# Will this change to a Trainium2 kernel pass its check?

The kernel runs 3 model parts in a row (gemma1b, dsv2, olmo1) on the 8 cores of one Trainium2 chip. It is written with Tile and Bass and kept as a source tree under src/, which a build step joins into one file. The check builds it, runs it in the instruction-level simulator with the race detector on, and compares the outputs with a reference. The source before the change passes.

## The change

~~~diff
--- a/src/common/exchange.py
+++ b/src/common/exchange.py
@@ -2,7 +2,7 @@
 from concourse.libnrt import get_dma_mask_from_physical, logical_to_physical_core_id, PhysicalAddress
 CHIP = [list(range(8))]
 class Round:
-    OPEN = 3
+    OPEN = 5
     def __init__(self, tc, into):
         self.tc, self.into, self.open = tc, into, []
     def __enter__(self):
--- a/src/dsv2/attn_out.py
+++ b/src/dsv2/attn_out.py
@@ -7,9 +7,9 @@
     a, z = (FIRST, OWN) if second else (0, FIRST)
     t = z - a
     parts, n = ((m.sums0, m.sums1), SPLIT) if second else ((m.sumsx,), TILES)
-    sq, out, root = (m.sqb, m.h2b, m.rsb) if second else (m.sqa, m.h2a, m.rsa)
-    banks, total = ((b[7], b[5]), b[6]) if second else ((b[0],), b[1])
-    uses = [*parts, m.x1, sq, root, out, m.y0a, c.ident, c.ones, c.gain, c.eps, total, *banks] + [m.hall2a, m.ha] * second
+    sq, outs, root = (m.sqb, (m.h2b0, m.h2b1), m.rsb) if second else (m.sqa, (m.h2a,), m.rsa)
+    banks, total = ((b[2], b[4]), b[5]) if second else ((b[0],), b[1])
+    uses = [*parts, m.x1, sq, root, *outs, m.y0a, c.ident, c.ones, c.gain, c.eps, total, *banks] + [m.hall2a, m.ha] * second
     with lanes.section("dsv2.attn_out", uses) as s:
         pe, act, dve = s.pe, s.act, s.dve
         s.warm()
@@ -28,8 +28,7 @@
             squared.append(act.up(norms.squares(nc, sq[:, tiles, :], m.x1[:, tiles, a:z])))
             nc.vector.wait_ge(dve.sem, x1)
             gains = norms.over_tokens(gain(c, "dsv2_g_m")[:, tiles], t)
-            sent = dve.up(nc.vector.tensor_tensor(out[:, tiles, :], m.x1[:, tiles, a:z], gains, ALU.mult))
-        s.free(dve, sent, out)
+            s.free(dve, dve.up(nc.vector.tensor_tensor(outs[i][:], m.x1[:, tiles, a:z], gains, ALU.mult)), outs[i])
         if second:
             s.free(dve, ffn_pack(nc, s, m), m.ha)
         for k in range(TILES):
--- a/src/dsv2/ffn.py
+++ b/src/dsv2/ffn.py
@@ -59,10 +59,9 @@
 def pack(nc, s, m):
     return s.dve.up(nc.vector.tensor_copy(m.ha[:].rearrange("p n (c t) -> p c n t", c=8), m.hall2a[:]))
 def pack_more(env, m):
-    for half, out in enumerate((m.hb0, m.hb1)):
-        with env.lanes.section("dsv2.pack_more", [m.hall2b, out]) as s:
-            tiles = slice(SPLIT * half, SPLIT * half + SPLIT)
-            s.dve.up(env.nc.vector.tensor_copy(out[:].rearrange("p n (c t) -> p c n t", c=8), m.hall2b[:, :, tiles, :]))
+    for arrived, out in ((m.hall2b0, m.hb0), (m.hall2b1, m.hb1)):
+        with env.lanes.section("dsv2.pack_more", [arrived, out]) as s:
+            s.dve.up(env.nc.vector.tensor_copy(out[:].rearrange("p n (c t) -> p c n t", c=8), arrived[:]))
 def lift_piece(env, m, first, last, split=0):
     nc, banks = env.nc, env.banks[:6] if split else env.banks[5 : 5 + min(3, last - first)]
     with env.lanes.section("dsv2.lift", [m.hb0, m.hb1, m.gate0, m.gate1, m.up0, m.up1, m.rootsb, m.act, m.hidb, *banks]) as s:
--- a/src/dsv2/plan.py
+++ b/src/dsv2/plan.py
@@ -46,13 +46,15 @@
     "sums1": (A + 27712, [128, 8, 8, 26], BF16),
     "x1": (A + 32480, [128, 16, 32], F32),
     "h2a": (A + 16352, [128, 16, 6], BF16),
-    "h2b": (A + 16544, [128, 16, 26], BF16),
+    "h2b0": (A + 16544, [128, 8, 26], BF16),
+    "h2b1": (A + 16960, [128, 8, 26], BF16),
     "rsa": (A + 13280, [128, 6], F32),
     "rsb": (A + 13312, [128, 26], F32),
     "rootsa": (CONST + 6112, [128, 8, 6], F32),
     "rootsb": (CONST + 2592, [128, 8, 26], F32),
     "hall2a": (A + 3328, [128, 8, 16, 6], BF16),
-    "hall2b": (A + 4864, [128, 8, 16, 26], BF16),
+    "hall2b0": (A + 4864, [128, 8, 8, 26], BF16),
+    "hall2b1": (A + 8192, [128, 8, 8, 26], BF16),
     "ha": (A + 17504, [128, 16, 48], BF16),
     "hb0": (A + 37088, [128, 8, 208], BF16),
     "hb1": (A + 40416, [128, 8, 208], BF16),
--- a/src/gemma1b/plan.py
+++ b/src/gemma1b/plan.py
@@ -65,7 +65,7 @@
     "partb": (A, [128, 8, 9, 16], BF16),
     "sumsa0": (A + 20544, [128, 8, 5, 32], BF16),
     "sumsa1": (A + 23104, [128, 8, 4, 32], BF16),
-    "sumsb": (A + 49792, [128, 8, 9, 16], BF16),
+    "sumsb": (W + 140800, [128, 8, 9, 16], BF16),
     "fold": (A + 11520, [128, 9, 32], F32),
     "fsq": (A + 12672, [128, 9, 32], BF16),
     "nat": (A + 20736, [128, 1152], BF16),
--- a/src/schedule.py
+++ b/src/schedule.py
@@ -112,7 +112,6 @@
         stream.gate()
         stream.batch(lifts[0])
         g_ffn.lift_waiting(env, g, 0, 1, 2)
-        warm.section(env, env.banks[7], 4)
         g_fold.start(env, g, 0)
         g_fold.start(env, g, 1)
         g_fold.finish(env, g, False, d.y0a)
@@ -140,7 +139,8 @@
     d_scores.run(env, d, g_ffn.lower_waiting(env, g))
 def dsv2_out(env, d, g, o):
     stream = env.stream
-    with Round(env.tc, [d.sumsx[:], d.sums0[:], d.sums1[:], d.hall2a[:], d.hall2b[:], g.sumsb[:], d.rootsa[:], d.rootsb[:]]) as r:
+    into = [d.sumsx[:], d.sums0[:], d.sums1[:], d.hall2a[:], d.hall2b0[:], d.hall2b1[:], d.rootsa[:], d.rootsb[:], g.sumsb[:]]
+    with Round(env.tc, into) as r:
         d_mix.start(env, d)
         r.scatter(0, d.partx[:])
         d_mix.products(env, d, 0)
@@ -150,12 +150,13 @@
         d_attn_out.run(env, d, False)
         r.gather(3, d.h2a[:])
         r.gather(6, d.rsa[:], "R p t -> S p R t")
+        d_attn_out.run(env, d, True)
+        r.gather(4, d.h2b0[:])
+        r.gather(5, d.h2b1[:])
+        r.gather(7, d.rsb[:], "R p t -> S p R t")
+        stream.sent(env.lanes)
         g_ffn.leave_lower(env, g)
-        r.scatter(5, g.partb[:])
-        d_attn_out.run(env, d, True)
-        r.gather(4, d.h2b[:])
-        r.gather(7, d.rsb[:], "R p t -> S p R t")
-        stream.sent(env.lanes)
+        r.scatter(8, g.partb[:])
         env.nc.scalar.preload_act_table_set(SILU)
         d_ffn.lift(env, d)
 def dsv2_ffn(env, d, g, o):
@@ -164,16 +165,10 @@
     stream.batch(*d_layer.lower_loads(env, d))
     more = o_layer.loads(env, o)
     stream.run((more["k"][:2], more["k"][2:]))
-    env.nc.scalar.preload_act_table_set(LOG_EXP)
-    warm.section(env, env.banks[7], 6)
-    g_fold.start(env, g)
     d_ffn.pack_more(env, d)
-    g_fold.finish(env, g, True, env.c.y0t)
-    env.nc.scalar.preload_act_table_set(SILU)
-    warm.section(env, env.banks[6], 4)
     d_ffn.lift_piece(env, d, 0, 3, split=SPLIT)
     d_ffn.lower(env, d)
-    g_output.rows(env, g)
+    g_fold.start(env, g)
 def settle(env, *last):
     env.nc.sync.clobber_nop([env.nc.sync.lower_ap(t[:]) for t in last])
 def tail(env, g, d, o, outs):
@@ -186,8 +181,6 @@
         env.stream.gate()
         more = o_layer.loads(env, o)
         env.stream.run((more["qkv"][:1], more["qkv"][1:]))
-        g_output.own(env, g, y0)
-        r.to_rank0(6, g.nat[:48, :], g_output.place(y0))
         d_ffn.lift_piece(env, d, 3, 6)
         nc.scalar.preload_act_table_set(LOG_EXP)
         d_fold.first(env, d)
@@ -200,8 +193,12 @@
         env.stream.run((more["v"][:2], more["v"][2:], more["wo"]))
         r.scatter(5, d.y1t[:, :, 0:6].rearrange("p (s n) t -> p s n t", s=8))
         o_scores.prepare(env, o)
+        g_fold.finish(env, g, True, env.c.y0t)
         for chunk in range(4):
             o_cache.run(env, o, chunk)
+        g_output.rows(env, g)
+        g_output.own(env, g, y0)
+        r.to_rank0(6, g.nat[:48, :], g_output.place(y0))
         d_ffn.lower_piece(env, d, 0, 4)
         o_token.run(env, o)
         d_ffn.lower_piece(env, d, 4, 9)
@@ -219,10 +216,10 @@
         r.to_rank0(7, d.nat0[:32, :], g_output.place(y1[0]))
         on_rank0(tc, lambda: d_output.store(env, y1, 0, outs[1]))
         d_fold.second(env, d, 1)
+        o_output.project(env, o)
+        r.to_rank0(9, o.y[:48, :], o_output.place(o.rows))
         d_output.rows(env, d, 1, outs[1], g_output.place)
         r.to_rank0(8, d.nat1[:32, :], g_output.place(y1[1]))
-        o_output.project(env, o)
-        r.to_rank0(9, o.y[:48, :], o_output.place(o.rows))
         o_output.store_own(env, o, outs[2])
         settle(env, d.sumsa, d.down, o.hall, o.mix, d.nat0, d.sumsb0, d.sumsb1, o.pt, o.p, o.new, o.st, o.s, o.hp, o.t, o.inv, o.vt, o.qr, o.prod,
                d.hidb, d.partb0, d.partb1, o.k0, o.k1, o.k2, o.k3, o.v0, o.v1, o.v2, o.v3, o.wq, o.wk, o.wv, *env.banks[:6])
~~~

## Review

The diff moves the Gemma fold, its rows and its output later in src/schedule.py, and moves g.sumsb to W + 140800 in src/gemma1b/plan.py. Which sections, loads and rounds stand between the new g_fold.start, g_fold.finish and g_output calls in the unchanged source of src/schedule.py?

~~~text
$ cat -n src/schedule.py | sed -n '136,215p'
136	        d_queries.turn(env, d)
137	        d_keys.rotary(env, d)
138	        d_keys.run(env, d)
139	    env.nc.gpsimd.tensor_copy(env.c.y0t[:, :, :OWN], d.y0a[:])
140	    d_scores.run(env, d, g_ffn.lower_waiting(env, g))
141	def dsv2_out(env, d, g, o):
142	    stream = env.stream
143	    with Round(env.tc, [d.sumsx[:], d.sums0[:], d.sums1[:], d.hall2a[:], d.hall2b[:], g.sumsb[:], d.rootsa[:], d.rootsb[:]]) as r:
144	        d_mix.start(env, d)
145	        r.scatter(0, d.partx[:])
146	        d_mix.products(env, d, 0)
147	        r.scatter(1, d.part0[:])
148	        d_mix.products(env, d, 1)
149	        r.scatter(2, d.part1[:])
150	        d_attn_out.run(env, d, False)
151	        r.gather(3, d.h2a[:])
152	        r.gather(6, d.rsa[:], "R p t -> S p R t")
153	        g_ffn.leave_lower(env, g)
154	        r.scatter(5, g.partb[:])
155	        d_attn_out.run(env, d, True)
156	        r.gather(4, d.h2b[:])
157	        r.gather(7, d.rsb[:], "R p t -> S p R t")
158	        stream.sent(env.lanes)
159	        env.nc.scalar.preload_act_table_set(SILU)
160	        d_ffn.lift(env, d)
161	def dsv2_ffn(env, d, g, o):
162	    stream = env.stream
163	    stream.gate()
164	    stream.batch(*d_layer.lower_loads(env, d))
165	    more = o_layer.loads(env, o)
166	    stream.run((more["k"][:2], more["k"][2:]))
167	    env.nc.scalar.preload_act_table_set(LOG_EXP)
168	    warm.section(env, env.banks[7], 6)
169	    g_fold.start(env, g)
170	    d_ffn.pack_more(env, d)
171	    g_fold.finish(env, g, True, env.c.y0t)
172	    env.nc.scalar.preload_act_table_set(SILU)
173	    warm.section(env, env.banks[6], 4)
174	    d_ffn.lift_piece(env, d, 0, 3, split=SPLIT)
175	    d_ffn.lower(env, d)
176	    g_output.rows(env, g)
177	def settle(env, *last):
178	    env.nc.sync.clobber_nop([env.nc.sync.lower_ap(t[:]) for t in last])
179	def tail(env, g, d, o, outs):
180	    nc, tc = env.nc, env.tc
181	    y0, y1 = g_output.buffer(env), d_output.buffers(env)
182	    into = [d.sumsa[:], o.hall[:], o.mixall[:], d.sumsb0[:], d.sumsb1[:], o.res[:], y0[:], y1[0][:], y1[1][:], o.rows[:], o.roots[:]]
183	    with Round(tc, into) as r:
184	        r.scatter(0, d.parta[:])
185	        env.stream.sent(env.lanes)
186	        env.stream.gate()
187	        more = o_layer.loads(env, o)
188	        env.stream.run((more["qkv"][:1], more["qkv"][1:]))
189	        g_output.own(env, g, y0)
190	        r.to_rank0(6, g.nat[:48, :], g_output.place(y0))
191	        d_ffn.lift_piece(env, d, 3, 6)
192	        nc.scalar.preload_act_table_set(LOG_EXP)
193	        d_fold.first(env, d)
194	        o_entry.start(env, o, d.y1t)
195	        r.gather(1, o.h[:])
196	        o_entry.finish(env, o)
197	        r.gather(10, o.rs[:], "R p t -> S p R t")
198	        env.stream.sent(env.lanes)
199	        env.stream.gate()
200	        env.stream.run((more["v"][:2], more["v"][2:], more["wo"]))
201	        r.scatter(5, d.y1t[:, :, 0:6].rearrange("p (s n) t -> p s n t", s=8))
202	        o_scores.prepare(env, o)
203	        for chunk in range(4):
204	            o_cache.run(env, o, chunk)
205	        d_ffn.lower_piece(env, d, 0, 4)
206	        o_token.run(env, o)
207	        d_ffn.lower_piece(env, d, 4, 9)
208	        r.scatter(3, d.partb0[:])
209	        d_ffn.lower_piece(env, d, 9, 14, o_scores.products(env, o, each=4))
210	        o_scores.weights(env, o)
211	        d_ffn.lower_piece(env, d, 14, 16)
212	        r.scatter(4, d.partb1[:])
213	        o_scores.flip(env, o)
214	        o_mix.run(env, o)
215	        r.gather(2, o.mix[:])
~~~

The lines show that the new g_fold.finish would follow o_scores.prepare and precede four o_cache.run chunks, and, with the diff, that dsv2_out's round gains a slot 8. From the OPEN hunk of src/common/exchange.py: what does OPEN bound, and which semaphore and wait does a slot number choose?

~~~text
$ cat -n src/common/exchange.py | sed -n '1,80p'
1	from concourse import mybir
2	from concourse.libnrt import get_dma_mask_from_physical, logical_to_physical_core_id, PhysicalAddress
3	CHIP = [list(range(8))]
4	class Round:
5	    OPEN = 3
6	    def __init__(self, tc, into):
7	        self.tc, self.into, self.open = tc, into, []
8	    def __enter__(self):
9	        self.ctx = self.tc.collective(replica_groups=CHIP, shared_outs=self.into, sems=2 * len(self.into))
10	        self.cc = self.ctx.__enter__()
11	        return self
12	    def __exit__(self, *exc):
13	        if exc[0] is None:
14	            self._end(0)
15	        return self.ctx.__exit__(*exc)
16	    def _end(self, but):
17	        while len(self.open) > but:
18	            sem, mine = self.open.pop(0)
19	            self.cc.wait_inc(sem, self.tc.nc.gpsimd.remote_dma_broadcast_local_sem_inc, acquire_for_writing=[mine], block_collective=True)
20	    def _send(self, i, mine, **how):
21	        self._end(self.OPEN)
22	        ended = self.cc.sems[len(self.into) + i]
23	        count = self.cc.remote_dma_broadcast_einops(self.into[i], mine, remote_sem=self.cc.sems[i], local_sem=ended, **how)
24	        self.open.append((ended, mine))
25	        self.cc.wait_inc(self.cc.sems[i], count, acquire=[self.into[i]])
26	    def gather(self, i, mine, pattern="R p n t -> S p R n t"):
27	        self._send(i, mine, repeat=pattern)
28	    def scatter(self, i, mine, pattern="R p S n t -> S p R n t"):
29	        self._send(i, mine, rearrange=pattern)
30	    def last_send(self):
31	        return self.cc.last_trigger
32	    def to_rank0(self, i, mine, place):
33	        tc, cc, every = self.tc, self.cc, self.into[i]
34	        for arm in tc.SwitchCoreId(engines=[mybir.EngineType.Pool], n=128):
35	            rank = arm.logical % 8
36	            if rank:
37	                pid, rid, mask = _route(arm, 0)
38	                cc.remote_dma(place(rank), mine, remote_sem=cc.sems[i], pid=pid, routing_id=rid, dma_engine_mask=mask)
39	            else:
40	                phys = [logical_to_physical_core_id(arm.logical + r, arm.node_id_4) for r in range(8)]
41	                total = sum(get_dma_mask_from_physical(p, phys[0]).bit_count() for p in phys[1:])
42	                cc.wait_inc(cc.sems[i], total, acquire=[every])
43	def _route(arm, rank):
44	    phys = logical_to_physical_core_id(arm.logical - arm.logical % 8 + rank, arm.node_id_4)
45	    to = PhysicalAddress.from_phys(phys, node_id=arm.node_id_4)
46	    return to.pnc, to.rid, get_dma_mask_from_physical(int(arm) % 128, phys)
47	def on_rank0(tc, body):
48	    for arm in tc.SwitchCoreId(engines=[mybir.EngineType.SP], n=128):
49	        if arm.logical % 8 == 0:
50	            body()
~~~

Those lines show that _send first ends the oldest sends down to OPEN and that only _end takes the source tile for writing; slot i uses sems[i] and sems[len(into)+i]. sumsb is now placed at W + 140800 and read late by g_fold. Which tiles of src/gemma1b/plan.py lie at that place, and what are partb, fold and nat?

~~~text
$ cat -n src/gemma1b/plan.py | sed -n '1,80p'
1	from src.common.arena import BF16, CONST, F32, WEIGHT as W, WORK as A
2	TABLE = {
3	    "wk0": (W, [128, 4, 256], BF16),
4	    "wk1": (W + 2048, [128, 5, 256], BF16),
5	    "wv": (W + 4608, [128, 9, 256], BF16),
6	    "wq": (W + 9216, [128, 9, 256], BF16),
7	    "wo": (W + 13824, [128, 2, 1152], BF16),
8	    "gate": (W + 22080, [128, 9, 864], BF16),
9	    "up0": (W + 37632, [128, 4, 864], BF16),
10	    "up1": (W + 44544, [128, 5, 864], BF16),
11	    "down": (W + 53184, [128, 7, 1152], BF16),
12	    "xo": (A, [128, 1152], BF16),
13	    "xt": (A + 2304, [128, 9, 48], F32),
14	    "sq": (A + 4032, [128, 9, 48], BF16),
15	    "xg": (A + 4896, [128, 9, 48], F32),
16	    "rs": (A + 49600, [128, 48], F32),
17	    "kprod": (A + 6624, [128, 4, 48], F32),
18	    "ksq": (A + 7392, [128, 2, 48], BF16),
19	    "krs": (A + 7584, [128, 48], F32),
20	    "kvo": (A + 7776, [128, 4, 48], BF16),
21	    "kvall": (A + 8160, [128, 8, 4, 48], BF16),
22	    "xgo": (A + 11232, [128, 9, 48], BF16),
23	    "xq": (W + 69312, [128, 2, 1152], BF16),
24	    "sqq": (W + 73920, [128, 9, 192], BF16),
25	    "xgq": (A + 20544, [128, 9, 192], BF16),
26	    "vt": (A + 47008, [128, 2, 384], BF16),
27	    "v": (A + 43168, [128, 3, 256], BF16),
28	    "qprod": (A + 15168, [128, 4, 192], F32),
29	    "qsq": (A + 18240, [128, 2, 192], BF16),
30	    "rq": (A + 19008, [128, 2], F32),
31	    "rs2": (A + 19072, [128, 48], F32),
32	    "pause": (W + 79744, [128, 1024], BF16),
33	    "qt": (A + 19776, [128, 2, 192], BF16),
34	    "sm": (A + 20544, [128, 2, 384], F32),
35	    "p": (A + 23616, [128, 2, 384], BF16),
36	    "qraw": (A + 25920, [128, 2, 192], F32),
37	    "kraw": (A + 27456, [128, 2, 48], F32),
38	    "pt": (A + 28224, [128, 3, 192], BF16),
39	    "st": (A + 29376, [128, 16], F32),
40	    "mix": (A + 29440, [128, 2, 192], BF16),
41	    "yhead0": (A + 15168, [128, 8, 5, 24], BF16),
42	    "yhead1": (A + 17088, [128, 8, 4, 24], BF16),
43	    "ysums0": (A + 49792, [128, 8, 5, 24], BF16),
44	    "ysums1": (A + 51712, [128, 8, 4, 24], BF16),
45	    "t": (A + 30208, [128, 9, 48], F32),
46	    "h2": (A + 31936, [128, 9, 32], BF16),
47	    "h2c": (A + 32512, [128, 9, 16], BF16),
48	    "x1": (A + 45280, [128, 9, 32], F32),
49	    "x1b": (CONST + 1920, [128, 9, 16], F32),
50	    "hall": (A + 32800, [128, 8, 9, 32], BF16),
51	    "hallc": (A + 37408, [128, 8, 9, 16], BF16),
52	    "roots": (A + 13280, [128, 8, 32], F32),
53	    "rootsc": (A + 14304, [128, 8, 16], F32),
54	    "eps2": (CONST + 2496, [128, 48], BF16),
55	    "root": (A + 14816, [128, 32], F32),
56	    "rootc": (A + 14944, [128, 16], F32),
57	    "xtg": (A + 20544, [128, 9, 48], F32),
58	    "ygg": (A + 22272, [128, 9, 48], F32),
59	    "gg": (A + 24000, [128, 9], F32),
60	    "act": (A, [128, 3, 256], F32),
61	    "hida": (A + 3072, [128, 7, 256], BF16),
62	    "hidb": (A + 52096, [128, 7, 128], BF16),
63	    "parta0": (A + 6912, [128, 8, 5, 32], BF16),
64	    "parta1": (A + 9472, [128, 8, 4, 32], BF16),
65	    "partb": (A, [128, 8, 9, 16], BF16),
66	    "sumsa0": (A + 20544, [128, 8, 5, 32], BF16),
67	    "sumsa1": (A + 23104, [128, 8, 4, 32], BF16),
68	    "sumsb": (A + 49792, [128, 8, 9, 16], BF16),
69	    "fold": (A + 11520, [128, 9, 32], F32),
70	    "fsq": (A + 12672, [128, 9, 32], BF16),
71	    "nat": (A + 20736, [128, 1152], BF16),
72	}
~~~

The move to W + 140800 in the src/gemma1b/plan.py hunk needs the same region compared in the other layers' plans. Which olmo1 tiles, with which offsets and shapes, can overlap the 2304 bytes of [8, 9, 16] BF16 from W + 140800?

~~~text
$ grep -rnE '\(|^[A-Z]|= ' src/olmo1/plan.py
2:TABLE = {
3:    **{f"k{i}": (W + 71424 + 6144 * i, [128, 24, 128], BF16) for i in range(4)},
4:    **{f"v{i}": (W + 46848 + 6144 * i, [128, 24, 128], BF16) for i in range(4)},
5:    "wq": (W + 96000, [128, 16, 256], BF16),
6:    "wk": (W + 104192, [128, 16, 256], BF16),
7:    "wv": (W + 138752, [128, 16, 256], BF16),
8:    "wo0": (W + 112384, [128, 8, 256], BF16),
9:    "wo1": (W + 146944, [128, 8, 256], BF16),
10:    "mean": (A + 3264, [128, 6], F32),
11:    "cen": (A + 2496, [128, 16, 6], F32),
12:    "sq": (A + 20320, [128, 16, 6], BF16),
13:    "rs": (A + 20704, [128, 6], F32),
14:    "roots": (CONST + 6304, [128, 8, 6], F32),
15:    "h": (A + 20512, [128, 16, 6], BF16),
16:    "hall": (A + 13280, [128, 8, 16, 6], BF16),
17:    "hp": (A + 17504, [128, 16, 48], BF16),
18:    "qk": (A + 14816, [128, 192], BF16),
19:    "turned": (A + 15200, [128, 192], F32),
20:    "qr": (A + 15968, [128, 192], BF16),
21:    "vt": (A + 16352, [128, 96], F32),
22:    "prod": (A + 16736, [128, 96], F32),
23:    "s": (A + 17120, [128, 96], F32),
24:    "st": (A + 17504, [128, 16], F32),
25:    "p": (A + 17568, [128, 128], BF16),
26:    "inv": (A + 17824, [128, 96], F32),
27:    "ps": (A + 11520, [128, 128], BF16),
28:    "pt": (A + 11776, [128, 2, 96], BF16),
29:    "new": (A + 18528, [128, 128], F32),
30:    "t": (A + 19040, [128, 96], F32),
31:    "mix": (A + 19424, [128, 2, 48], BF16),
32:    "mixall": (A + 52256, [128, 8, 2, 48], BF16),
33:    "res": (A + 30400, [128, 8, 2, 6], BF16),
34:    "yt": (A + 30592, [128, 96], BF16),
35:    "rows": (A + 7424, [128, 1792], BF16),
36:    "y": (A + 31296, [128, 256], BF16),
~~~

olmo1's wv fills W + 138752 to W + 146944 (16*256*2 = 8192), so it covers the new sumsb, W + 140800 to W + 143104. olmo1's ps and pt, A + 11520 to A + 12160, lie on gemma1b's fold from A + 11520. From the g_fold calls of the diff: which tiles do start and finish of src/gemma1b/fold.py read and write, and what survives between them?

~~~text
$ cat -n src/gemma1b/fold.py | sed -n '1,70p'
1	from src.common import ffn, norms
2	from src.common.consts import ALU, gain
3	from src.gemma1b.config import FIRST, OWN, SPLIT, TILES
4	PARTS = ((0, SPLIT), (SPLIT, TILES))
5	def _view(m, second):
6	    a, z = (FIRST, OWN) if second else (0, FIRST)
7	    return z - a, m.fsq[:, :, : z - a], m.fold[:, :, : z - a]
8	def start(env, m, part=None):
9	    nc, c, second = env.nc, env.c, part is None
10	    t, sq, yg = _view(m, second)
11	    (a, z), sums, bank = ((0, TILES), m.sumsb, env.banks[7]) if second else (PARTS[part], (m.sumsa0, m.sumsa1)[part], env.banks[7 - part])
12	    with env.lanes.section("gemma.fold", [sums, m.fold, m.fsq, c.ident, c.gain, bank]) as s:
13	        s.warm()
14	        full = ffn.fold(nc, s.pe, c.ident, bank[:, : (z - a) * t], lambda r: sums[:, r, :, :])
15	        y = bank[:, : (z - a) * t].rearrange("p (n t) -> p n t", n=z - a)
16	        nc.scalar.wait_ge(s.pe.sem, full)
17	        got = s.act.up(norms.squares(nc, sq[:, a:z, :], y))
18	        s.free(s.act, got, m.fsq)
19	        nc.vector.wait_ge(s.act.sem, got)
20	        s.dve.up(nc.vector.tensor_tensor(yg[:, a:z, :], y, norms.over_tokens(gain(c, "gemma1b_g_m2")[:, a:z], t), ALU.mult))
21	def finish(env, m, second, out):
22	    nc, c, bank = env.nc, env.c, env.banks[6 if second else 5]
23	    t, sq, yg = _view(m, second)
24	    x1 = m.x1b if second else m.x1
25	    eps2 = m.eps2[:, FIRST:] if second else m.eps2[:, :FIRST]
26	    with env.lanes.section("gemma.folded", [m.fold, m.fsq, m.rs2, m.eps2, x1, out, c.ident, c.ones, bank]) as s:
27	        s.warm()
28	        nc.tensor.matmul(bank[:, :t], c.ident[:, :], eps2, start=True, stop=False)
29	        for k in range(TILES):
30	            last = nc.tensor.matmul(bank[:, :t], c.ones[:, :], sq[:, k, :], start=False, stop=k == TILES - 1)
31	        root = norms.root(nc, s, m.rs2[:, :t], bank[:, :t], 0.0, (s.pe, s.pe.up(last)))
32	        nc.vector.wait_ge(s.act.sem, root)
33	        scaled = s.dve.up(nc.vector.tensor_tensor(yg, yg, norms.over_tiles(m.rs2[:, :t], TILES), ALU.mult))
34	        nc.vector.wait_ge(s.dve.sem, scaled)
35	        dst = out[:, :, FIRST:] if out is c.y0t else out[:]
36	        s.free(s.dve, s.dve.up(nc.vector.tensor_tensor(dst, yg, x1[:], ALU.add)), out)
37	        s.tick(s.dve)
~~~

The src/gemma1b/plan.py lines gave fold at A + 11520 with 9*32*4 = 1152 bytes and nat at A + 20736; olmo1's ps and pt overlap fold. From the o_scores.prepare call that the new g_fold.finish follows: which function of src/olmo1/scores.py writes ps or pt, and which tiles and banks does prepare take?

~~~text
$ cat -n src/olmo1/scores.py | sed -n '1,70p'
1	from concourse import mybir
2	from src.common.arena import half
3	from src.common.consts import ACT, ALU
4	from src.olmo1.config import CHUNK, HALF, PAIRS, SCALE, SEQS, cached
5	def products(env, m, each=3):
6	    nc, c, b = env.nc, env.c, env.banks
7	    keys = (m.k0, m.k1, m.k2, m.k3)
8	    def steps(s):
9	        for _ in range(12):
10	            yield
11	        nc.tensor.matmul(b[3][:PAIRS, 0:1], m.prod[:, :], c.ones32[:, :], start=True, stop=True)
12	        for pair in range(PAIRS):
13	            chunk, at = divmod(cached(pair), CHUNK)
14	            last = nc.tensor.matmul(b[0][:, pair : pair + 1], keys[chunk][:, at, :], m.qr[:, pair : pair + 1], start=True, stop=True)
15	            if pair % each == each - 1 and pair < PAIRS - 1:
16	                yield
17	        nc.vector.wait_ge(s.pe.sem, s.pe.up(last))
18	        copied = s.dve.up(nc.vector.tensor_copy(m.s[:], b[0][:, :PAIRS]))
19	        for _ in range(5):
20	            yield
21	        nc.tensor.wait_ge(s.dve.sem, copied)
22	        done = s.pe.up(nc.tensor.transpose(b[1][:PAIRS, :128], m.s[:, :], c.ident32[:, :]))
23	        s.free(s.pe, done, b[1], b[3])
24	    return (*keys, m.qr, m.s, m.prod, c.ident32, c.ones32, b[0], b[1], b[3]), steps
25	def weights(env, m):
26	    nc, b = env.nc, env.banks
27	    with env.lanes.section("olmo.weights", [m.st, m.p, m.ps, m.new, b[1], b[3]]) as s:
28	        act, dve = s.act, s.dve
29	        st = lambda i: m.st[:PAIRS, i : i + 1]
30	        a = dve.up(nc.vector.reduce_max(st(0), b[1][:PAIRS, :128], axis=mybir.AxisListType.X))
31	        nc.vector.wait_ge(dve.sem, a)
32	        a = dve.up(nc.vector.tensor_tensor(st(1), st(0), b[3][:PAIRS, 0:1], ALU.max))
33	        nc.vector.wait_ge(dve.sem, a)
34	        a = dve.up(nc.vector.tensor_scalar(st(2), st(1), -SCALE, None, ALU.mult))
35	        nc.scalar.wait_ge(dve.sem, a)
36	        act.up(nc.scalar.activation(m.p[:PAIRS, :], b[1][:PAIRS, :128], ACT.Exp, bias=st(2), scale=SCALE))
37	        e = act.up(nc.scalar.activation(st(3), b[3][:PAIRS, 0:1], ACT.Exp, bias=st(2), scale=SCALE))
38	        nc.vector.wait_ge(act.sem, e)
39	        dve.up(nc.vector.tensor_copy(m.ps[:PAIRS, HALF:], m.p[:PAIRS, :HALF]))
40	        dve.up(nc.vector.tensor_copy(m.ps[:PAIRS, :HALF], m.p[:PAIRS, HALF:]))
41	        dve.up(nc.vector.tensor_copy(m.new[:PAIRS, :], st(3).to_broadcast([PAIRS, 128])))
42	def prepare(env, m):
43	    env.nc.gpsimd.memset(m.pt[:], 0.0)
44	def flip(env, m):
45	    nc, c, b = env.nc, env.c, env.banks
46	    with env.lanes.section("olmo.flip", [m.p, m.ps, m.pt, m.new, c.ident, c.ident32, c.ones, b[2], b[4], b[6]]) as s:
47	        pe, act, dve = s.pe, s.act, s.dve
48	        flipped = pe.up(nc.tensor.transpose(half(b[2])[:, :PAIRS], m.p[:PAIRS, :], c.ident[:PAIRS, :PAIRS]))
49	        flopped = pe.up(nc.tensor.transpose(half(b[6])[:, :PAIRS], m.ps[:PAIRS, :], c.ident[:PAIRS, :PAIRS]))
50	        nc.tensor.matmul(b[4][:, :PAIRS], m.new[:PAIRS, :], c.ident32[:PAIRS, :PAIRS], start=True, stop=True)
51	        nc.vector.wait_ge(pe.sem, flipped)
52	        nc.scalar.wait_ge(pe.sem, flopped)
53	        for h in range(2):
54	            rows, cols = slice(64 * h, 64 * h + 64), slice(SEQS * h, SEQS * h + SEQS)
55	            plain = dve.up(nc.vector.tensor_copy(m.pt[rows, h, cols], half(b[2])[rows, cols]))
56	            other = act.up(nc.scalar.copy(m.pt[rows, 1 - h, cols], half(b[6])[rows, cols]))
57	        nc.tensor.wait_ge(dve.sem, plain)
58	        nc.tensor.wait_ge(act.sem, other)
59	        for j in range(2):
60	            last = nc.tensor.matmul(b[4][:, 128 : 128 + PAIRS], c.ones[:, :], m.pt[:, j, :], start=j == 0, stop=j == 1)
61	        pe.up(last)
~~~

The src/gemma1b/plan.py lines put fold at A + 11520 and fsq at A + 12672, which now live past more of the dsv2 work. From the src/dsv2/plan.py hunk: which dsv2 tiles lie on these bytes, on W + 140800, or on h2a, h2b0, h2b1, rsa and rsb, sources of dsv2_out's sends?

~~~text
$ cat -n src/dsv2/plan.py | sed -n '1,80p'
1	from src.common.arena import BF16, CONST, F32, WEIGHT as W, WORK as A
2	TABLE = {
3	    "wkv": (W + 69312, [128, 16, 576], BF16),
4	    "wq": (W + 87744, [128, 16, 384], BF16),
5	    "wqr": (W + 100032, [128, 9, 128], BF16),
6	    "lift": (W + 104128, [128, 4, 512], BF16),
7	    "wo": (W + 108224, [128, 2, 2048], BF16),
8	    "gate0": (W + 116480, [128, 5568], BF16),
9	    "gate1": (W + 127616, [128, 5568], BF16),
10	    "up0": (W, [128, 5568], BF16),
11	    "up1": (W + 11136, [128, 5568], BF16),
12	    "down": (W + 22272, [128, 6, 2048], BF16),
13	    "wtmp": (A + 39712, [128, 2, 384], F32),
14	    "y0a": (CONST + 5536, [128, 9, 32], BF16),
15	    "yall": (W + 138752, [128, 8, 9, 32], BF16),
16	    "sqall": (W + 143360, [128, 9, 256], BF16),
17	    "rsq": (A + 53952, [128, 2], F32),
18	    "yg": (A + 25152, [128, 16, 32], BF16),
19	    "sq": (A + 15328, [128, 9, 32], BF16),
20	    "sqa": (A + 15328, [128, 16, 6], BF16),
21	    "sqb": (A + 15520, [128, 16, 26], BF16),
22	    "lv": (A + 13280, [128, 4, 256], BF16),
23	    "rs": (A + 17376, [128, 32], F32),
24	    "lat": (A + 17504, [128, 5, 32], BF16),
25	    "latg": (A + 17824, [128, 4, 32], F32),
26	    "lsq": (A + 18336, [128, 4, 32], BF16),
27	    "lrs": (A + 18592, [128, 32], F32),
28	    "mixa": (A + 18720, [128, 2, 48], BF16),
29	    "mixb": (A + 18912, [128, 2, 208], BF16),
30	    "latall": (A + 29920, [128, 8, 5, 32], BF16),
31	    "q": (A + 32480, [128, 3, 256], BF16),
32	    "kn": (A + 34016, [128, 2, 256], BF16),
33	    "kr": (A + 16352, [128, 2, 256], BF16),
34	    "v": (A + 36064, [128, 2, 256], BF16),
35	    "t": (A + 47008, [128, 2, 256], F32),
36	    "kt": (A + 20736, [128, 2, 256], F32),
37	    "sm": (W + 146944, [128, 4, 256], F32),
38	    "st": (A + 53888, [128, 16], F32),
39	    "p": (W + 138752, [128, 4, 256], BF16),
40	    "pt": (W + 144896, [128, 2, 2, 256], BF16),
41	    "partx": (A + 37088, [128, 8, 16, 6], BF16),
42	    "part0": (A + 38624, [128, 8, 8, 26], BF16),
43	    "part1": (A + 41952, [128, 8, 8, 26], BF16),
44	    "sumsx": (A + 22848, [128, 8, 16, 6], BF16),
45	    "sums0": (A + 24384, [128, 8, 8, 26], BF16),
46	    "sums1": (A + 27712, [128, 8, 8, 26], BF16),
47	    "x1": (A + 32480, [128, 16, 32], F32),
48	    "h2a": (A + 16352, [128, 16, 6], BF16),
49	    "h2b": (A + 16544, [128, 16, 26], BF16),
50	    "rsa": (A + 13280, [128, 6], F32),
51	    "rsb": (A + 13312, [128, 26], F32),
52	    "rootsa": (CONST + 6112, [128, 8, 6], F32),
53	    "rootsb": (CONST + 2592, [128, 8, 26], F32),
54	    "hall2a": (A + 3328, [128, 8, 16, 6], BF16),
55	    "hall2b": (A + 4864, [128, 8, 16, 26], BF16),
56	    "ha": (A + 17504, [128, 16, 48], BF16),
57	    "hb0": (A + 37088, [128, 8, 208], BF16),
58	    "hb1": (A + 40416, [128, 8, 208], BF16),
59	    "act": (A + 34560, [128, 3, 208], F32),
60	    "hida": (A + 19744, [128, 6, 48], BF16),
61	    "hidb": (A, [128, 6, 208], BF16),
62	    "parta": (A + 23232, [128, 8, 16, 6], BF16),
63	    "sumsa": (A + 24768, [128, 8, 16, 6], BF16),
64	    "partb0": (A + 37920, [128, 8, 8, 26], BF16),
65	    "partb1": (A + 41248, [128, 8, 8, 26], BF16),
66	    "sumsb0": (A + 44576, [128, 8, 8, 26], BF16),
67	    "sumsb1": (A + 47904, [128, 8, 8, 26], BF16),
68	    "y1t": (A + 51232, [128, 16, 32], BF16),
69	    "nat0": (A + 23232, [128, 1024], BF16),
70	    "nat1": (A + 20736, [128, 1024], BF16),
71	}
~~~

start writes fold and fsq and finish reads both; prepare in src/olmo1/scores.py line 43 is a Pool memset of pt, A + 11776 to A + 12160, inside fold from A + 11520 to A + 12672, and it comes first. From src.common.arena, imported by the plans: where are table tiles placed and allocated?

~~~text
$ grep -rnE 'TABLE|arena|import.*tile|tile\(|release|override|_addr|overlap' src
src/olmo1/output.py:1:from src.common.arena import half
src/olmo1/plan.py:1:from src.common.arena import BF16, CONST, F32, WEIGHT as W, WORK as A
src/olmo1/plan.py:2:TABLE = {
src/olmo1/cache.py:1:from src.common.arena import half
src/olmo1/scores.py:2:from src.common.arena import half
src/gemma1b/output.py:3:from src.common.arena import BF16
src/gemma1b/plan.py:1:from src.common.arena import BF16, CONST, F32, WEIGHT as W, WORK as A
src/gemma1b/plan.py:2:TABLE = {
src/gemma1b/scores.py:1:from src.common.arena import half
src/gemma1b/entry.py:3:from src.common.arena import half
src/schedule.py:39:    g = env.arena.lay("gemma", g_plan.TABLE)
src/schedule.py:40:    d = env.arena.lay("dsv2", d_plan.TABLE)
src/schedule.py:41:    o = env.arena.lay("olmo", o_plan.TABLE)
src/schedule.py:42:    t = setup.place(nc, env.arena)
src/schedule.py:63:        setup.fill_gains(nc, env.lanes, env.arena, env.c, t)
src/schedule.py:64:        setup.fill_own(nc, env.lanes, env.arena, env.c, t)
src/schedule.py:71:        setup.fill_queries(nc, env.lanes, env.arena, env.c, t)
src/schedule.py:90:        setup.fill_rest(nc, env.lanes, env.arena, env.c, t)
src/common/arena.py:9:        self.slab = stack.enter_context(nc.sbuf_tensor("arena", [128, END // 4], F32, align_bytes=64))
src/common/setup.py:3:from src.common.arena import BF16, F32, WEIGHT, half
src/common/setup.py:23:def place(nc, arena):
src/common/setup.py:24:    t = arena.lay("setup", TEMPS)
src/common/setup.py:64:def fill_gains(nc, lanes, arena, c, t):
src/common/setup.py:65:    b = arena.banks
src/common/setup.py:71:def fill_own(nc, lanes, arena, c, t):
src/common/setup.py:72:    bank = arena.banks[2]
src/common/setup.py:78:def fill_queries(nc, lanes, arena, c, t):
src/common/setup.py:79:    bank = arena.banks[2]
src/common/setup.py:96:def fill_rest(nc, lanes, arena, c, t):
src/common/setup.py:97:    b = arena.banks
src/common/consts.py:3:from src.common.arena import BF16, CONST, F32
src/common/consts.py:14:TABLE = {
src/common/leave.py:1:from src.common.arena import half
src/common/env.py:2:from src.common.arena import Arena
src/common/env.py:8:        self.arena = Arena(tc.nc, stack)
src/common/env.py:9:        self.banks = self.arena.banks
src/common/env.py:11:        self.c = self.arena.lay("const", consts.TABLE)
src/dsv2/output.py:2:from src.common.arena import BF16
src/dsv2/plan.py:1:from src.common.arena import BF16, CONST, F32, WEIGHT as W, WORK as A
src/dsv2/plan.py:2:TABLE = {
(42 lines in all)
~~~

The grep shows src/common/arena.py line 9 making one slab named arena as a raw sbuf_tensor, and src/schedule.py lines 39 to 42 laying the tables over it. How does lay turn an offset into a tile, with or without a slot or a wait that would keep pt and fold apart?

~~~text
$ cat -n src/common/arena.py | sed -n '1,60p'
1	from types import SimpleNamespace
2	from concourse import mybir
3	BF16, F32 = mybir.dt.bfloat16, mybir.dt.float32
4	CONST, WORK, WEIGHT, END = 0, 7616, 61696, 212800
5	class Arena:
6	    def __init__(self, nc, stack):
7	        self.nc = nc
8	        self.base = -(-nc.sbuf_base // 64) * 64
9	        self.slab = stack.enter_context(nc.sbuf_tensor("arena", [128, END // 4], F32, align_bytes=64))
10	        assert nc.sbuf_base - self.base >= END, (nc.sbuf_base, self.base)
11	        self.banks = [stack.enter_context(nc.psum_tensor(f"bank{i}", [128, 512], F32)) for i in range(8)]
12	    def lay(self, prefix, table):
13	        out = {}
14	        for name, (at, shape, dtype) in table.items():
15	            size = 2 if dtype == BF16 else 4
16	            for n in shape[1:]:
17	                size *= n
18	            assert at % 32 == 0 and at + size <= END, (prefix, name, at, size)
19	            out[name] = self.nc.alloc_sbuf_tensor_at(f"{prefix}_{name}", shape, dtype, offset=self.base + at)
20	        return SimpleNamespace(**out)
21	def half(bank):
22	    return bank[:, :].bitcast(BF16)
~~~

prepare's memset carries no section, unlike fold.start and finish, which list m.fold in lanes.section. From the lanes.section calls in src/gemma1b/fold.py: how does section in src/common acquire and order the listed tiles?

~~~text
$ grep -rnE 'class |def |acquire|tile_critical|critical|lower_ap|free|wait' src/common/lanes.py
grep: src/common/lanes.py: No such file or directory
~~~

lay in src/common/arena.py line 19 only calls alloc_sbuf_tensor_at at base plus offset: no slot and no release. The section lookup showed nothing, as its file is elsewhere. From alloc_sbuf_tensor_at: does the library record an owner of written bytes, so that finish reading fold after the pt memset is a reported read?

~~~text
$ grep -rnE 'alloc_sbuf_tensor_at|[Ss]tale|clobbered|last_writer|another tensor|overwritten by|uninitiali[sz]ed|shadow' lib/concourse
(library or docs, not printed)
~~~

The grep did not show alloc_sbuf_tensor_at or an owner record; it showed an uninitialized-read check at lib/concourse/timeline_sim.py line 176 and a shadow_memory field at lib/concourse/tile_rust.pyi line 474. Is there a rule, in the library's words, about reading bytes that a different tensor last wrote, or only about unwritten bytes?

~~~text
$ grep -rnE 'class ShadowMemory|(other|different|another|wrong|newer|later|dead|freed|overlapping) (raw )?(tensor|tile|allocation)|[Uu]ninit.*(SBUF|sbuf|read)|stale read|released tile|previous owner' lib/concourse
(library or docs, not printed)
~~~

The last result answers the question: lib/concourse/bass_interp_rust.pyi lines 453 to 465 make the default read check raise for unwritten bytes and also for another tensor's bytes. fold data of row n=2 starts 256 bytes in, where pt starts, so finish would read bytes that the memset took. The OPEN and wv orders stay partly open. Does the run of the changed kernel report that read?

## Verdict

1. The change puts g_fold.start at the end of dsv2_ffn and g_fold.finish in tail, after o_scores.prepare. Before, both stood in dsv2_ffn (schedule.py 169 and 171), ahead of prepare (202).
2. start writes fold (fold.py 20); finish reads it (fold.py 33). fold is A + 11520 to A + 12672 (9*32*4 = 1152). pt is A + 11776 to A + 12160 (2*96*2 = 384).
3. prepare is a Pool memset of pt (scores.py 43). Rows of fold are 32*4 = 128 bytes, with 16*4 = 64 used, so rows 2, 3 and 4 (bytes 256, 384, 512) fall in pt's bytes 256 to 640. arena.py 19 places tensors at fixed offsets, with no slot that would keep the two apart.
4. sumsb, W + 140800 to W + 143104, lies under olmo1's wv (W + 138752 to W + 146944). start reads sumsb before tail's qkv load, and finish does not read it; the load's wait was not read, so this is open but likely ordered.
5. OPEN = 5 delays source releases. Slots 0 to 8 match the new list. The tail's later sends end parta at mix's send; a full list of other writers was not read, so this is open.
6. The fold hazard weighs most. Program order likely gives start, memset, finish, so finish reads pt's bytes; the simulator's read check, on by default, raises for another tensor's bytes.

Forecast: bad read.

## The check

~~~text
tile_stack_gemma1b_dsv2_olmo1.py: 49 modules, 2097 lines
E   concourse.bass_interp.WorkerFailure: Worker process crashed during simulation: 1 (exit code 1), 2 (exit code 1), 3 (exit code 1), 4 (exit code 1), 5 (exit code 1), 6 (exit code 1), 7 (exit code 1), 8 (exit code 1)
E   Worker 1 raised RuntimeError: Attempt to read data for sbuf tensor timed_kernel/gemma_fold_177 (id: 90) accessed memory that's potentially conflicting with
E     - timed_kernel/olmo_pt_281 (debug: Some(OpDebugInfo(OpDebugInfoData { op_name: None, tensorizer_id: None, filename: Some("tile_stack_gemma1b_dsv2_olmo1.py"), lineno: Some(22), bass_funcname: Some("common_arena__Arena.lay"), kernel_name: Some("test_tile_stack_gemma1b_dsv2_olmo1:timed_kernel"), 
E    [len(self.mem_ids) = 215]
E   caused by RuntimeError: in instruction I-2970: OpDebugInfo(OpDebugInfoData { op_name: None, tensorizer_id: None, filename: Some("tile_stack_gemma1b_dsv2_olmo1.py"), lineno: Some(87), bass_funcname: Some("common_order__Engine.__getattr__.<locals>.call"), kernel_name: Some("test_tile_stack_gemma1b_dsv2_olmo1:timed_kernel"), 
E   (The other workers' errors are in this exception's `raised`, and on stderr.)
1 failed
~~~

## Finding the cause

The run's output confirms a read of gemma_fold against olmo_pt. Curing it by moving prepare leaves finish late, so its output c.y0t has to be written before its readers. From the call g_fold.finish(env, g, True, env.c.y0t): which sections read y0t, and which use m.pt or o.pt?

~~~text
$ grep -rnE 'y0t|[mo]\.pt\b|prepare\(' src
src/olmo1/mix.py:7:    with env.lanes.section("olmo.mix", [*values, m.pt, m.vt, m.t, m.inv, m.mix, b[4], b[5]]) as s:
src/olmo1/mix.py:13:                last = nc.tensor.matmul(both(b[5][:, :PAIRS])[:, :, q], values[chunk][:, at + j, :], both(m.pt[:, j, :])[:, :, q], start=j == 0, stop=j == 1)
src/olmo1/scores.py:42:def prepare(env, m):
src/olmo1/scores.py:43:    env.nc.gpsimd.memset(m.pt[:], 0.0)
src/olmo1/scores.py:46:    with env.lanes.section("olmo.flip", [m.p, m.ps, m.pt, m.new, c.ident, c.ident32, c.ones, b[2], b[4], b[6]]) as s:
src/olmo1/scores.py:55:            plain = dve.up(nc.vector.tensor_copy(m.pt[rows, h, cols], half(b[2])[rows, cols]))
src/olmo1/scores.py:56:            other = act.up(nc.scalar.copy(m.pt[rows, 1 - h, cols], half(b[6])[rows, cols]))
src/olmo1/scores.py:60:            last = nc.tensor.matmul(b[4][:, 128 : 128 + PAIRS], c.ones[:, :], m.pt[:, j, :], start=j == 0, stop=j == 1)
src/gemma1b/mix.py:5:    with env.lanes.section("gemma.mix", [m.v, m.pt, m.mix, m.wo, m.yhead0, m.yhead1, *b[:2], *b[3:8]]) as s:
src/gemma1b/mix.py:10:                last = nc.tensor.matmul(b[part][:, :Q], m.v[:, i, 128 * part : 128 * part + 128], m.pt[:, i, :], start=i == 0, stop=i == 2)
src/gemma1b/output.py:7:    with env.lanes.section("gemma.rows", [c.y0t, c.ident, m.nat, b[4], b[7]]) as s:
src/gemma1b/output.py:8:        leave.rows(env.nc, s, (b[4], b[7]), c.ident, lambda k: c.y0t[:, k, :], OWN, TILES, m.nat)
src/gemma1b/fold.py:35:        dst = out[:, :, FIRST:] if out is c.y0t else out[:]
src/gemma1b/scores.py:6:    uses = [m.qt, m.rq, m.kvall, m.vt, m.v, m.sm, m.p, m.pt, m.st, c.mask1, c.ident, *b[:5]]
src/gemma1b/scores.py:30:            dve.up(nc.vector.tensor_copy(m.pt[:, :, ROWS * g : ROWS * g + ROWS], half(b[2 + g])[:, 0 : 3 * ROWS].rearrange("p (i q) -> p i q", i=3)))
src/schedule.py:96:    d_ffn.prepare(env, d.gate0, d.gate1, d.up0)
src/schedule.py:97:    d_keys.prepare(env, d)
src/schedule.py:129:        d_ffn.prepare(env, d.up1)
src/schedule.py:138:    env.nc.gpsimd.tensor_copy(env.c.y0t[:, :, :OWN], d.y0a[:])
src/schedule.py:195:        o_scores.prepare(env, o)
src/schedule.py:196:        g_fold.finish(env, g, True, env.c.y0t)
src/schedule.py:224:        settle(env, d.sumsa, d.down, o.hall, o.mix, d.nat0, d.sumsb0, d.sumsb1, o.pt, o.p, o.new, o.st, o.s, o.hp, o.t, o.inv, o.vt, o.qr, o.prod,
src/common/consts.py:31:    "y0t": (CONST + 6528, [128, 9, 48], BF16),
src/dsv2/ffn.py:5:def prepare(env, *tensors):
src/dsv2/scores.py:5:    with lanes.section("dsv2.scores", [m.q, m.rsq, m.kn, m.kr, m.sm, m.p, m.pt, m.st, m.v, c.mask2, c.ident, *b[:6], *beside[0]]) as s:
src/dsv2/scores.py:18:                last = nc.tensor.matmul(b[h][:, :256], m.v[:, k, 128 * h : 128 * h + 128], m.pt[:, h, k, :], start=k == 0, stop=k == 1)
src/dsv2/scores.py:28:                turned.append(dve.up(nc.vector.tensor_copy(m.pt[:, h, :, :].rearrange("p k q -> p (k q)"), half(b[4 + h])[:, :512])))
src/dsv2/keys.py:19:def prepare(env, m):
~~~

The run's output names gemma_fold and olmo_pt for Worker 1 only. From check.log: do the other workers report that same pair, or does another pair of tensors conflict as well?

~~~text
$ grep -rnE 'Worker [0-9]+ raised|potentially|    - timed_kernel|RaceCond|SemaphoreRace|caused by' check.log
33:RuntimeError: Attempt to read data for sbuf tensor timed_kernel/gemma_fold_177 (id: 90) accessed memory that's potentially conflicting with
53:RuntimeError: Attempt to read data for sbuf tensor timed_kernel/gemma_fold_177 (id: 90) accessed memory that's potentially conflicting with
73:RuntimeError: Attempt to read data for sbuf tensor timed_kernel/gemma_fold_177 (id: 90) accessed memory that's potentially conflicting with
93:RuntimeError: Attempt to read data for sbuf tensor timed_kernel/gemma_fold_177 (id: 90) accessed memory that's potentially conflicting with
113:RuntimeError: Attempt to read data for sbuf tensor timed_kernel/gemma_fold_177 (id: 90) accessed memory that's potentially conflicting with
133:RuntimeError: Attempt to read data for sbuf tensor timed_kernel/gemma_fold_177 (id: 90) accessed memory that's potentially conflicting with
153:RuntimeError: Attempt to read data for sbuf tensor timed_kernel/gemma_fold_177 (id: 90) accessed memory that's potentially conflicting with
173:RuntimeError: Attempt to read data for sbuf tensor timed_kernel/gemma_fold_177 (id: 90) accessed memory that's potentially conflicting with
190:E   Worker 1 raised RuntimeError: Attempt to read data for sbuf tensor timed_kernel/gemma_fold_177 (id: 90) accessed memory that's potentially conflicting with
191:E     - timed_kernel/olmo_pt_281 (debug: Some(OpDebugInfo(OpDebugInfoData { op_name: None, tensorizer_id: None, filename: Some("tile_stack_gemma1b_dsv2_olmo1.py"), lineno: Some(22), bass_funcname: Some("common_arena__Arena.lay"), kernel_name: Some("test_tile_stack_gemma1b_dsv2_olm
193:E   caused by RuntimeError: in instruction I-2970: OpDebugInfo(OpDebugInfoData { op_name: None, tensorizer_id: None, filename: Some("tile_stack_gemma1b_dsv2_olmo1.py"), lineno: Some(87), bass_funcname: Some("common_order__Engine.__getattr__.<locals>.call"), kernel_name: Some("test
~~~

The changed src/schedule.py tail is the file to patch, and o_scores.prepare has to come after g_fold.finish there. What is the exact order of calls around prepare, finish and the o_cache chunks in it now?

~~~text
$ cat -n src/schedule.py | sed -n '160,226p'
160	        env.nc.scalar.preload_act_table_set(SILU)
161	        d_ffn.lift(env, d)
162	def dsv2_ffn(env, d, g, o):
163	    stream = env.stream
164	    stream.gate()
165	    stream.batch(*d_layer.lower_loads(env, d))
166	    more = o_layer.loads(env, o)
167	    stream.run((more["k"][:2], more["k"][2:]))
168	    d_ffn.pack_more(env, d)
169	    d_ffn.lift_piece(env, d, 0, 3, split=SPLIT)
170	    d_ffn.lower(env, d)
171	    g_fold.start(env, g)
172	def settle(env, *last):
173	    env.nc.sync.clobber_nop([env.nc.sync.lower_ap(t[:]) for t in last])
174	def tail(env, g, d, o, outs):
175	    nc, tc = env.nc, env.tc
176	    y0, y1 = g_output.buffer(env), d_output.buffers(env)
177	    into = [d.sumsa[:], o.hall[:], o.mixall[:], d.sumsb0[:], d.sumsb1[:], o.res[:], y0[:], y1[0][:], y1[1][:], o.rows[:], o.roots[:]]
178	    with Round(tc, into) as r:
179	        r.scatter(0, d.parta[:])
180	        env.stream.sent(env.lanes)
181	        env.stream.gate()
182	        more = o_layer.loads(env, o)
183	        env.stream.run((more["qkv"][:1], more["qkv"][1:]))
184	        d_ffn.lift_piece(env, d, 3, 6)
185	        nc.scalar.preload_act_table_set(LOG_EXP)
186	        d_fold.first(env, d)
187	        o_entry.start(env, o, d.y1t)
188	        r.gather(1, o.h[:])
189	        o_entry.finish(env, o)
190	        r.gather(10, o.rs[:], "R p t -> S p R t")
191	        env.stream.sent(env.lanes)
192	        env.stream.gate()
193	        env.stream.run((more["v"][:2], more["v"][2:], more["wo"]))
194	        r.scatter(5, d.y1t[:, :, 0:6].rearrange("p (s n) t -> p s n t", s=8))
195	        o_scores.prepare(env, o)
196	        g_fold.finish(env, g, True, env.c.y0t)
197	        for chunk in range(4):
198	            o_cache.run(env, o, chunk)
199	        g_output.rows(env, g)
200	        g_output.own(env, g, y0)
201	        r.to_rank0(6, g.nat[:48, :], g_output.place(y0))
202	        d_ffn.lower_piece(env, d, 0, 4)
203	        o_token.run(env, o)
204	        d_ffn.lower_piece(env, d, 4, 9)
205	        r.scatter(3, d.partb0[:])
206	        d_ffn.lower_piece(env, d, 9, 14, o_scores.products(env, o, each=4))
207	        o_scores.weights(env, o)
208	        d_ffn.lower_piece(env, d, 14, 16)
209	        r.scatter(4, d.partb1[:])
210	        o_scores.flip(env, o)
211	        o_mix.run(env, o)
212	        r.gather(2, o.mix[:])
213	        on_rank0(tc, lambda: g_output.store(env, y0, outs[0], after=r.last_send()))
214	        d_fold.second(env, d, 0)
215	        d_output.rows(env, d, 0, outs[1], g_output.place)
216	        r.to_rank0(7, d.nat0[:32, :], g_output.place(y1[0]))
217	        on_rank0(tc, lambda: d_output.store(env, y1, 0, outs[1]))
218	        d_fold.second(env, d, 1)
219	        o_output.project(env, o)
220	        r.to_rank0(9, o.y[:48, :], o_output.place(o.rows))
221	        d_output.rows(env, d, 1, outs[1], g_output.place)
222	        r.to_rank0(8, d.nat1[:32, :], g_output.place(y1[1]))
223	        o_output.store_own(env, o, outs[2])
224	        settle(env, d.sumsa, d.down, o.hall, o.mix, d.nat0, d.sumsb0, d.sumsb1, o.pt, o.p, o.new, o.st, o.s, o.hp, o.t, o.inv, o.vt, o.qr, o.prod,
225	               d.hidb, d.partb0, d.partb1, o.k0, o.k1, o.k2, o.k3, o.v0, o.v1, o.v2, o.v3, o.wq, o.wk, o.wv, *env.banks[:6])
226	        on_rank0(tc, lambda: (d_output.store(env, y1, 1, outs[1]), o_output.store(env, o, outs[2])))
~~~

finish runs on bank 6, now in tail, and start on bank 7 at the end of dsv2_ffn, per src/gemma1b/fold.py lines 11 and 22. From the d_ffn calls in the diff: which banks do lift_piece, lower and lower_piece in src/dsv2/ffn.py hold?

~~~text
$ cat -n src/dsv2/ffn.py | sed -n '56,130p'
56	    nc, b = env.nc, env.banks
57	    with env.lanes.section("dsv2.lower", [m.hida, m.down, m.parta, *b[:4]]) as s:
58	        _lower(nc, s, m, b[:4], range(TILES), m.hida, lambda n: m.parta[:, :, n, :], (), 8 * FIRST, sent=m.parta)
59	def pack(nc, s, m):
60	    return s.dve.up(nc.vector.tensor_copy(m.ha[:].rearrange("p n (c t) -> p c n t", c=8), m.hall2a[:]))
61	def pack_more(env, m):
62	    for arrived, out in ((m.hall2b0, m.hb0), (m.hall2b1, m.hb1)):
63	        with env.lanes.section("dsv2.pack_more", [arrived, out]) as s:
64	            s.dve.up(env.nc.vector.tensor_copy(out[:].rearrange("p n (c t) -> p c n t", c=8), arrived[:]))
65	def lift_piece(env, m, first, last, split=0):
66	    nc, banks = env.nc, env.banks[:6] if split else env.banks[5 : 5 + min(3, last - first)]
67	    with env.lanes.section("dsv2.lift", [m.hb0, m.hb1, m.gate0, m.gate1, m.up0, m.up1, m.rootsb, m.act, m.hidb, *banks]) as s:
68	        if last == len(HIDDEN_ROWS):
69	            nc.vector.wait_ge(s.dve.sem, s.dve.up(nc.vector.memset(m.hidb[:, 5, :], 0.0)))
70	        _lift(nc, s, m, banks, TILES_ROWS[first:last], m.hidb, lambda k: (m.hb0, m.hb1)[k // SPLIT][:, k % SPLIT, :], 8 * (OWN - FIRST), split)
71	def lower_piece(env, m, first, last, beside=((), lambda s: None)):
72	    nc, b = env.nc, env.banks
73	    parts = m.partb0, m.partb1
74	    halves = range(first // SPLIT, (last - 1) // SPLIT + 1)
75	    with env.lanes.section("dsv2.lower", [m.hidb, m.down, *(parts[h] for h in halves), *b[5 : 5 + min(3, last - first)], *beside[0]]) as s:
76	        _lower(nc, s, m, b[5:8], range(first, last), m.hidb, lambda n: parts[n // SPLIT][:, :, n % SPLIT, :], (), 8 * (OWN - FIRST), beside[1](s), (SPLIT, *parts) if len(halves) > 1 else None, parts[1] if last == TILES else ())
~~~

The printed lines show eight fold reports, one named pair, pt next needed in flip, y0t next read by g_output.rows at line 199 after finish, and lift_piece taking banks 0 to 5 with split and banks from 5 to 7 without, lower_piece banks from 5 to 7 and those of beside. g_output.rows takes banks 4 and 7 right after o_cache.run. Which banks and tiles does o_cache.run in src/olmo1/cache.py use, and does a bank stay live past it?

~~~text
$ cat -n src/olmo1/cache.py | sed -n '1,40p'
1	from src.common.arena import half
2	from src.olmo1.config import CHUNK, HALF
3	BANKS = ((0, 1, 2), (3, 4, 0), (1, 2, 3), (4, 0, 1))
4	def run(env, m, chunk):
5	    nc, c, b = env.nc, env.c, [env.banks[i] for i in BANKS[chunk]]
6	    keys = (m.k0, m.k1, m.k2, m.k3)[chunk]
7	    with env.lanes.section("olmo.cache", [keys, c.ident, *b]) as s:
8	        pe, act, dve = s.pe, s.act, s.dve
9	        freed = []
10	        for g, at in enumerate(range(0, CHUNK, 8)):
11	            bank = half(b[g % len(b)])
12	            if g >= len(b):
13	                line, count = freed[g - len(b)]
14	                nc.tensor.wait_ge(line.sem, count)
15	            for i in range(8):
16	                end = nc.tensor.transpose(bank[:, 128 * i : 128 * i + 128], keys[:, at + i, :], c.ident[:, :])
17	            full = pe.up(end)
18	            order = lambda ap, names: ap.rearrange(f"p ({names} s) -> p b j h s", b=4, j=2, h=2, s=HALF)
19	            dst, got = order(keys[:, at : at + 8, :].rearrange("p n e -> p (n e)"), "b h j"), order(bank[:, :], "b j h")
20	            if (g + chunk) % 2:
21	                nc.vector.wait_ge(pe.sem, full)
22	                freed.append((dve, dve.up(nc.vector.tensor_copy(dst, got))))
23	            else:
24	                nc.scalar.wait_ge(pe.sem, full)
25	                freed.append((act, act.up(nc.scalar.copy(dst, got))))
~~~

After the swap, Pool's memset would stand behind finish. From the Pool memset in src/olmo1/scores.py line 43: which other gpsimd instructions does src/ issue that could stand around it?

~~~text
$ grep -rnE gpsimd src
src/olmo1/scores.py:43:    env.nc.gpsimd.memset(m.pt[:], 0.0)
src/schedule.py:138:    env.nc.gpsimd.tensor_copy(env.c.y0t[:, :, :OWN], d.y0a[:])
src/common/stream.py:9:        pool = self.tc.nc.gpsimd
src/common/stream.py:13:            s.pool.up(self.tc.nc.gpsimd.nop())
src/common/stream.py:15:                self.tc.nc.gpsimd.wait_ge(s.pool.sem, s.pool.n)
src/common/stream.py:16:                s.pool.up(self.tc.nc.gpsimd.memset(t[:], 0.0))
src/common/stream.py:17:            self.tc.nc.gpsimd.nop().then_inc(self.left, 1)
src/common/order.py:1:ENGINES = {"pe": "tensor", "act": "scalar", "dve": "vector", "pool": "gpsimd"}
src/common/order.py:72:        self.pool.up(self.tc.nc.gpsimd.nop())
src/common/setup.py:30:        nc.vector.wait_ge(s.pool.sem, s.pool.up(nc.gpsimd.iota(t.diag[:], [[1, 128]], base=0, channel_multiplier=-1)))
src/common/setup.py:33:        s.pool.up(nc.gpsimd.iota(t.key1[:], [[1, 8], [8, 48]], base=0, channel_multiplier=0))
src/common/setup.py:101:        keys = pool.up(nc.gpsimd.iota(t.key2[:], [[1, 8], [8, 32]], base=0, channel_multiplier=0))
src/common/exchange.py:19:            self.cc.wait_inc(sem, self.tc.nc.gpsimd.remote_dma_broadcast_local_sem_inc, acquire_for_writing=[mine], block_collective=True)
src/dsv2/queries.py:34:        nc.gpsimd.wait_ge(act.sem, got)
src/dsv2/queries.py:35:        with_cos = pool.up(nc.gpsimd.tensor_tensor(wide(m.t[:, 0, :]), wide(m.q[:, 2, :]), order(c.cos2[:]), ALU.mult))
src/dsv2/ffn.py:7:        env.nc.gpsimd.memset(t[:, 8 * 684 :], 0.0)
src/dsv2/ffn.py:9:    env.nc.gpsimd.memset(m.down[:, 5, :], 0.0)
src/dsv2/keys.py:10:        with_cos = pool.up(nc.gpsimd.tensor_tensor(wide(m.kt[:, 0, :]), raw, order(c.cos2[:]), ALU.mult))
src/dsv2/keys.py:11:        s.free(pool, pool.up(nc.gpsimd.tensor_copy(m.lv[:].rearrange("p k (c j) -> p c k j", c=8), m.latall[:, :, :L, :])), m.lv)
src/dsv2/keys.py:20:    env.nc.gpsimd.memset(m.kr[:], 0.0)
~~~

The Gemma rows are now written and sent after the cache chunks, at schedule.py lines 199 to 201, and stored at 213. From the g_output calls in the diff: where do own and buffer in src/gemma1b/output.py place y0, and what does store wait for?

~~~text
$ cat -n src/gemma1b/output.py | sed -n '1,40p'
1	from concourse import mybir
2	from src.common import leave
3	from src.common.arena import BF16
4	from src.gemma1b.config import OWN, TILES, WIDTH
5	def rows(env, m):
6	    c, b = env.c, env.banks
7	    with env.lanes.section("gemma.rows", [c.y0t, c.ident, m.nat, b[4], b[7]]) as s:
8	        leave.rows(env.nc, s, (b[4], b[7]), c.ident, lambda k: c.y0t[:, k, :], OWN, TILES, m.nat)
9	def buffer(env):
10	    return env.nc.dram_tensor("y0_all", [8 * OWN, WIDTH], BF16)
11	def place(every):
12	    return lambda r: every.rearrange("(j c) d -> c j d", c=8)[r]
13	def own(env, m, every):
14	    env.nc.scalar.dma_start(place(every)(0), m.nat[:OWN, :])
15	def store(env, every, out, after):
16	    late = mybir.DependencyInfo(mybir.DependencyClass.Sync, mybir.DependencyReason.DATA)
17	    for at in range(0, 8 * OWN, 96):
18	        piece = env.nc.sync.dma_start(out[at : at + 96, :], every[at : at + 96, :])
19	        env.tc.add_manual_dep(piece.ins, after.ins.name, late, reason="the send goes first")
~~~

The cache chunks use banks 0 to 4, each filled and copied out inside its section, and own reads nat with a Scalar DMA; store is tied to the last send. One open order is the wv load over sumsb. From the stream.gpsimd lines of the last grep: how do sent, gate and run in src/common/stream.py order a load behind earlier readers of its bytes?

~~~text
$ cat -n src/common/stream.py | sed -n '1,70p'
1	class Stream:
2	    DEPTH = 8
3	    TURN = 24000
4	    def __init__(self, tc):
5	        self.tc, self.turn = tc, 0
6	        self.sems = [tc.alloc_semaphore(f"stream{i}") for i in range(self.DEPTH)]
7	        self.left, self.ticks, self.need = tc.alloc_semaphore("left"), 0, 0
8	    def sent(self, lanes, pause=(), arrived=()):
9	        pool = self.tc.nc.gpsimd
10	        if arrived:
11	            pool.keepalive_nop([pool.lower_ap(t[:]) for t in arrived])
12	        with lanes.section("sent", list(pause[:1])) as s:
13	            s.pool.up(self.tc.nc.gpsimd.nop())
14	            for t in pause:
15	                self.tc.nc.gpsimd.wait_ge(s.pool.sem, s.pool.n)
16	                s.pool.up(self.tc.nc.gpsimd.memset(t[:], 0.0))
17	            self.tc.nc.gpsimd.nop().then_inc(self.left, 1)
18	        self.ticks += 1
19	    def gate(self):
20	        self.need = self.ticks
21	    def batch(self, *loads, queue=None):
22	        queue = queue or self.tc.nc.sync
23	        sem = self.sems[self.turn % self.DEPTH]
24	        loads = [piece for load in loads for piece in self._cut(*load)]
25	        tensors = list({id(load[0]): load[0] for load in loads}.values())
26	        with self.tc.tile_critical(name=f"load{self.turn}", done={(sem, 16 * len(loads)): [t[:] for t in tensors]}):
27	            if self.need:
28	                queue.wait_ge(self.left, self.need)
29	                self.need = 0
30	            for tensor, source, *dst in loads:
31	                queue.dma_start(dst[0] if dst else tensor[:], source).then_inc(sem, 16)
32	        self.turn += 1
33	    def _cut(self, tensor, source, *dst):
34	        into = dst[0] if dst else tensor[:]
35	        if len(into.shape) < 3:
36	            return [(tensor, source, into)]
37	        rows, row = into.shape[1], 2 * into.shape[0] // 16
38	        for n in into.shape[2:]:
39	            row *= n
40	        step = max(1, self.TURN // row)
41	        return [(tensor, source[:, at : min(at + step, rows)], into[:, at : min(at + step, rows)]) for at in range(0, rows, step)]
42	    def run(self, batches):
43	        for loads in batches:
44	            self.batch(*loads)
45	def pieces(tensor, source, cuts, dst=None):
46	    dst = tensor[:] if dst is None else dst
47	    edges = [0, *cuts, source.shape[1]]
48	    return [(tensor, source[:, a:z, :], dst[:, a:z, :]) for a, z in zip(edges, edges[1:])]
~~~

The memset of pt carries no section of its own, so its order behind finish comes from elsewhere. From src/common/order.py, named by the gpsimd grep: what does a section acquire for its listed tiles, and what does free release early?

~~~text
$ cat -n src/common/order.py | sed -n '1,80p'
1	ENGINES = {"pe": "tensor", "act": "scalar", "dve": "vector", "pool": "gpsimd"}
2	class Engine:
3	    def __init__(self, engines, line, engine):
4	        self.engines, self.line, self.engine, self.waits = engines, line, engine, []
5	    def wait_ge(self, sem, count):
6	        if self.engines.section:
7	            self.waits.append((sem, count))
8	            self.engines.section.lines[self.line].learn(sem, count)
9	        else:
10	            self.engine.wait_ge(sem, count)
11	    def flush(self):
12	        for sem, count in self.waits:
13	            self.engine.wait_ge(sem, count)
14	        self.waits = []
15	    def __getattr__(self, name):
16	        op = getattr(self.engine, name)
17	        section = self.engines.section
18	        if not section or not callable(op):
19	            return op
20	        def call(*args, **kwargs):
21	            first, self.waits = self.waits[:1], self.waits[1:]
22	            self.flush()
23	            ins = op(*args, **kwargs)
24	            for sem, count in first:
25	                ins.wait_op(sem, count, "sem-ge")
26	            section.lines[self.line].touch(ins, [*args, *kwargs.values()])
27	            return ins
28	        return call if name not in ("lower_ap", "preload_act_table_set") else op
29	class Engines:
30	    def __init__(self, nc):
31	        self.nc, self.section = nc, None
32	        for line, name in ENGINES.items():
33	            setattr(self, name, Engine(self, line, getattr(nc, name)))
34	    def __getattr__(self, name):
35	        return getattr(self.nc, name)
36	class Line:
37	    def __init__(self, section, sem):
38	        self.section, self.sem, self.n = section, sem, 0
39	        self.order, self.open, self.last = {}, [], {}
40	        self.known, self.marks = {}, [{}]
41	    def learn(self, sem, count):
42	        for line in self.section.lines.values():
43	            if line.sem is sem:
44	                seen = {**(line.marks[count] if count <= line.n else {}), line: count}
45	                self.known |= {other: max(n, self.known.get(other, 0)) for other, n in seen.items()}
46	    def touch(self, ins, operands):
47	        self.order[ins.ins.name] = at = len(self.order)
48	        self.open += [(at, x.tensor.name) for x in operands if hasattr(x, "tensor")]
49	    def up(self, ins):
50	        ins.then_inc(self.sem, 1)
51	        self.n += 1
52	        at = self.order.get(ins.ins.name, -1)
53	        self.last |= {name: self.n for i, name in self.open if i <= at}
54	        self.open = [(i, name) for i, name in self.open if i > at]
55	        self.marks.append({**self.known, self: self.n})
56	        return self.n
57	class Section:
58	    def __init__(self, tc, engines, name, sems, uses):
59	        self.tc, self.engines, self.name, self.uses, self.done = tc, engines, name, list(uses), {}
60	        self.lines = {e: Line(self, sems[e]) for e in ENGINES}
61	        self.early = set()
62	    def __enter__(self):
63	        self.pe, self.act, self.dve, self.pool = self.lines.values()
64	        self.ctx = self.tc.tile_critical(name=self.name, done=self.done)
65	        self.ctx.__enter__()
66	        self.engines.section = self
67	        return self
68	    def free(self, line, count, *tensors):
69	        self.done.setdefault((line.sem, count), []).extend(t[:] for t in tensors)
70	        self.early |= {id(t) for t in tensors}
71	    def warm(self):
72	        self.pool.up(self.tc.nc.gpsimd.nop())
73	    def tick(self, line):
74	        engine = getattr(self.engines, next(ENGINES[e] for e in ENGINES if self.lines[e] is line))
75	        engine.wait_ge(line.sem, line.n)
76	        line.up(engine.nop())
77	    def _users(self, name):
78	        users = [(line, line.last[name]) for line in self.lines.values() if name in line.last]
79	        users = users or [(line, line.n) for line in self.lines.values() if line.n]
80	        for line, n in users:
~~~

order.py lines 62 to 70 show a section as a tile_critical whose done map names tiles, and stream.py lines 26 to 31 show a load naming its target tensors; neither shows the rule for overlapping bytes, so the wv load stays open. pt is next touched in flip, at schedule.py line 210. Does moving prepare behind finish cure the reported read?

All eight reports in check.log name gemma_fold; the one whose other tensor is printed, Worker 1's, names olmo_pt. g_fold.start (schedule.py 171) writes the used 64 bytes of each row of fold, A + 11520 to A + 12672. o_scores.prepare (195) then issues a Pool memset of pt (scores.py 43), A + 11776 to A + 12160, which covers fold's bytes 256 to 640. g_fold.finish (196) then reads fold on the vector engine (fold.py 33) and finds bytes last written through pt. The trigger is the added finish line below prepare in tail; before the change, finish stood in dsv2_ffn, ahead of prepare. The next use of pt is in o_scores.flip (210), so prepare can follow finish, and the late fold of the change is kept.

~~~diff
--- a/src/schedule.py
+++ b/src/schedule.py
@@ -192,8 +192,8 @@
         env.stream.gate()
         env.stream.run((more["v"][:2], more["v"][2:], more["wo"]))
         r.scatter(5, d.y1t[:, :, 0:6].rearrange("p (s n) t -> p s n t", s=8))
+        g_fold.finish(env, g, True, env.c.y0t)
         o_scores.prepare(env, o)
-        g_fold.finish(env, g, True, env.c.y0t)
         for chunk in range(4):
             o_cache.run(env, o, chunk)
         g_output.rows(env, g)
~~~

The fold read finds its own bytes and the memset of pt comes after it; the check likely passes. The orders left open, the wv load over sumsb and the later source releases under OPEN = 5, could still raise another error.

~~~text
tile_stack_gemma1b_dsv2_olmo1.py: 49 modules, 2097 lines
Relative error of output 0 in the simulator: 5.162e-03
Relative error of output 1 in the simulator: 6.758e-03
Relative error of output 2 in the simulator: 7.625e-03
1 passed
~~~

The fix was run again with one part left out at a time (lines of the changed kernel):
- src/schedule.py:195: needed; without it: E   concourse.bass_interp.WorkerFailure: Worker process crashed during simulation: 1 (exit code 1), 2 (exit code 1), 3 (exit code 1), 4 (exit code 1), 5 (exit code 1), 6 (exit code 1), 7 (exit code 1)
- src/schedule.py:196: needed; without it: E   concourse.bass_interp.WorkerFailure: Worker process crashed during simulation: 1 (exit code 1), 2 (exit code 1), 3 (exit code 1), 4 (exit code 1), 6 (exit code 1), 7 (exit code 1), 8 (exit code 1)

## Why

In src/gemma1b/plan.py, fold occupies A + 11520 to A + 12672; in src/olmo1/plan.py, pt occupies A + 11776 to A + 12160, inside it. The change kept g_fold.start in dsv2_ffn and put g_fold.finish in tail, one line below o_scores.prepare. prepare is a Pool memset of pt (src/olmo1/scores.py line 43), so finish, which reads fold (src/gemma1b/fold.py line 33), met bytes last written through pt. The run reported gemma_fold conflicting with olmo_pt. With those two lines swapped and the rest of the change kept, the check passed, so the two runs isolate their order.

To carry away: with fold and pt on shared bytes, the order start, memset of pt, finish failed, and the order start, finish, memset of pt held.

Read before the verdict: src/schedule.py:136-215, src/common/exchange.py:1-80, src/gemma1b/plan.py:1-80, src/gemma1b/fold.py:1-70, src/olmo1/scores.py:1-70, src/dsv2/plan.py:1-80, src/common/arena.py:1-60.
